# Will this change to a Trainium2 kernel pass its check?

The kernel runs 3 model parts in a row (lintf, moonenc, read2) on the 8 cores of one Trainium2 chip. It is written with Tile and Bass and kept as a source tree under src/, which a build step joins into one file. The check builds it, runs it in the instruction-level simulator with the race detector on, and compares the outputs with a reference. The source before the change passes.

## The change

~~~diff
--- a/src/moonenc/attend.py
+++ b/src/moonenc/attend.py
@@ -3,25 +3,24 @@
 from src.moonenc import config as C
 def heads(K, l):
     pe, act, dve, M, T = K.pe, K.act, K.dve, K.m, K.mm
-    x = M.qkvA
+    x, pe0 = M.qkvA, l * C.PE_B
     pe.wait_ge(T.land_qkv[l], 16)
-    k0, k1, q = (banks.half(K.pairs, n)[:52] for n in (4, 5, 6))
-    for n, out in enumerate((k0, k1)):
-        mm.turn(pe, K.c.ident, [(out[:, i * P : (i + 1) * P], x[:, 3 * n + i, 52:104]) for i in range(3)]).then_inc(T.peB, 1)
-    mm.turn(pe, K.c.ident, [(q[:, i * P : (i + 1) * P], x[:, i, 0:52]) for i in range(6)]).then_inc(T.peB, 1)
-    dve.wait_ge(T.peB, l * C.PE_B + 1)
-    dve.tensor_copy(M.kT[:52, :384], k0[:, :384]).then_inc(T.dvB, 1)
-    act.wait_ge(T.peB, l * C.PE_B + 2)
+    k0, k1, q0, q1 = (banks.half(K.pairs, n)[:52] for n in (4, 5, 7, 6))
+    for out, tiles, cols in ((k0, range(3), slice(52, 104)), (k1, range(3, 6), slice(52, 104)), (q0, range(1), slice(0, 52)), (q1, range(1, 6), slice(0, 52))):
+        pairs = [(out[:, n * P : (n + 1) * P], x[:, i, cols]) for n, i in enumerate(tiles)]
+        mm.turn(pe, K.c.ident, pairs).then_inc(T.peB, 1)
+    act.wait_ge(T.peB, pe0 + 2)
     act.activation(M.kT[:52, 384:], k1[:, :384], AF.Copy).then_inc(T.acB, 1)
-    dve.wait_ge(T.peB, l * C.PE_B + 3)
-    dve.tensor_copy(M.qT[:52], q[:, :768]).then_inc(T.dvB, 1)
+    for n, (dst, src) in enumerate(((M.kT[:52, :384], k0[:, :384]), (M.qT[:52, :P], q0[:, :P]), (M.qT[:52, P:], q1[:, : 5 * P]))):
+        dve.wait_ge(T.peB, pe0 + (1, 3, 4)[n])
+        dve.tensor_copy(dst, src).then_inc(T.dvB, 1)
 def moved(l, i):
     on_act = sum(t <= i for t in C.ON_ACT)
     return l * len(C.ON_ACT) + on_act, l * (6 - len(C.ON_ACT)) + i + 1 - on_act
 def scores(K, l, i):
     pe, M, T = K.pe, K.m, K.mm
-    if i == 0:
-        pe.wait_ge(T.dvB, l * C.DV_B + 2)
+    if i < 2:
+        pe.wait_ge(T.dvB, l * C.DV_B + 2 + i)
         pe.wait_ge(T.acB, l * C.AC_B + 1)
     if i >= 2:
         pe.wait_ge(T.ex, 6 * l + i - 1)
@@ -71,16 +70,15 @@
     dve.wait_ge(T.ex, 6 * l + 6)
     dve.reciprocal(M.rs[:], M.rs[:]).then_inc(T.dvB, 1)
     dve.wait_ge(T.va, 6 * l + 6)
-    dve.wait_ge(T.dvB, l * C.DV_B + 3)
+    dve.wait_ge(T.dvB, l * C.DV_B + 4)
     out = banks.bank(K.pairs, 6)[:, :312].rearrange("p (i e) -> p i e", e=52)
     dve.tensor_tensor(M.mix[:], out, M.rs[:].unsqueeze(2).to_broadcast([P, 6, 52]), OP.mult).then_inc(T.dvB, 1)
-    pool.wait_ge(T.dvB, l * C.DV_B + 4)
+    pool.wait_ge(T.dvB, l * C.DV_B + 5)
     exchange.scatter(pool, M.mixA[:], M.mix[:], T.land_mix[l], getattr(T, f"out_mix{l}"), "R (S r) i e -> S (i r) R e", r=16)
 def run(K, l):
     def spin(count):
         warm.spin(K.pe, K.c.ident, banks.bank(K.pairs, 7), count)
     heads(K, l)
-    spin(1)
     for i in range(2):
         scores(K, l, i)
         row_max(K, l, i)
--- a/src/moonenc/config.py
+++ b/src/moonenc/config.py
@@ -7,6 +7,6 @@
 GAIN, VEC = 32, 32
 ROW = 64
 PE_A, AC_A, DV_A, PO_A = 5, 5, 12, 1
-PE_B, AC_B, DV_B = 3, 1, 4
+PE_B, AC_B, DV_B = 4, 1, 5
 PE_C, AC_C, DV_C, PO_C = 8, 5, 9, 1
 
--- a/src/moonenc/program.py
+++ b/src/moonenc/program.py
@@ -34,21 +34,23 @@
         project.turn_by_position(K, l)
         if l == 0:
             late.window(K, LC.LATE_WINDOWS[1])
+            spin(4, 5)
             late.send(K, 0)
             late.wait_all(K, K.pe, LC.LATE_WINDOWS[1].stop)
         else:
             fill.window(K, WINDOWS[2])
+            spin(4, 2)
             fill.wait_all(K, K.pe, WINDOWS[2].stop)
         attend.run(K, l)
         if l == 0:
             late.window(K, LC.LATE_WINDOWS[2])
-            mlp.merge(K, l, lambda: late.window(K, LC.LATE_WINDOWS[3]))
+            mlp.merge(K, l, lambda: (late.window(K, LC.LATE_WINDOWS[3]), spin(0, 3)))
             late.send(K, 1)
             late.wait_all(K, K.pe, 12)
         else:
             fill.window(K, WINDOWS[3])
             late.total(K, 1)
-            mlp.merge(K, l, lambda: (fill.window(K, WINDOWS[4]), K.pe.wait_ge(K.lm.y, 3)))
+            mlp.merge(K, l, lambda: (fill.window(K, WINDOWS[4]), spin(0, 2), K.pe.wait_ge(K.lm.y, 3)))
             fill.wait_all(K, K.pe, WINDOWS[4].stop)
         mlp.hidden(K, l)
         mlp.second(K, l)
--- a/src/read2/program.py
+++ b/src/read2/program.py
@@ -1,9 +1,11 @@
+from src.common import banks, warm
 from src.read2 import combine, fill, mlp, readout
 from src.read2.config import WINDOWS
 def enter(K):
     K.dve.wait_ge(K.mm.dvC, 18)
     mlp.enter(K)
     fill.window(K, WINDOWS[5])
+    warm.spin(K.pe, K.c.ident, banks.bank(K.pairs, 4), 5)
     mlp.hidden(K)
     mlp.partial(K)
     fill.window(K, WINDOWS[6])
~~~

## Review

The diff splits the query transposes in heads over two pair halves, 7 and 6, drops spin(1) in run and raises PE_B and DV_B. Read from the hunk of src/moonenc/attend.py: which banks, waits and later writers does the file hold around heads and scores?

~~~text
$ cat -n src/moonenc/attend.py | sed -n '1,80p'
1	from src.common import banks, exchange, mm, softmax, warm
2	from src.common.names import AF, OP, P
3	from src.moonenc import config as C
4	def heads(K, l):
5	    pe, act, dve, M, T = K.pe, K.act, K.dve, K.m, K.mm
6	    x = M.qkvA
7	    pe.wait_ge(T.land_qkv[l], 16)
8	    k0, k1, q = (banks.half(K.pairs, n)[:52] for n in (4, 5, 6))
9	    for n, out in enumerate((k0, k1)):
10	        mm.turn(pe, K.c.ident, [(out[:, i * P : (i + 1) * P], x[:, 3 * n + i, 52:104]) for i in range(3)]).then_inc(T.peB, 1)
11	    mm.turn(pe, K.c.ident, [(q[:, i * P : (i + 1) * P], x[:, i, 0:52]) for i in range(6)]).then_inc(T.peB, 1)
12	    dve.wait_ge(T.peB, l * C.PE_B + 1)
13	    dve.tensor_copy(M.kT[:52, :384], k0[:, :384]).then_inc(T.dvB, 1)
14	    act.wait_ge(T.peB, l * C.PE_B + 2)
15	    act.activation(M.kT[:52, 384:], k1[:, :384], AF.Copy).then_inc(T.acB, 1)
16	    dve.wait_ge(T.peB, l * C.PE_B + 3)
17	    dve.tensor_copy(M.qT[:52], q[:, :768]).then_inc(T.dvB, 1)
18	def moved(l, i):
19	    on_act = sum(t <= i for t in C.ON_ACT)
20	    return l * len(C.ON_ACT) + on_act, l * (6 - len(C.ON_ACT)) + i + 1 - on_act
21	def scores(K, l, i):
22	    pe, M, T = K.pe, K.m, K.mm
23	    if i == 0:
24	        pe.wait_ge(T.dvB, l * C.DV_B + 2)
25	        pe.wait_ge(T.acB, l * C.AC_B + 1)
26	    if i >= 2:
27	        pe.wait_ge(T.ex, 6 * l + i - 1)
28	    for n in range(2):
29	        out = K.pairs[i % 2][:, n, :384]
30	        last = pe.matmul(out, M.qT[:, i * P : (i + 1) * P], M.kT[:, n * 384 : (n + 1) * 384], start=True, stop=True)
31	    last.then_inc(T.sc, 1)
32	def row_max(K, l, i):
33	    K.dve.wait_ge(K.mm.sc, 6 * l + i + 1)
34	    softmax.minus_max(K.dve, K.m.nm[:, i : i + 1], K.pairs[i % 2][:, :, :384]).then_inc(K.mm.mx, 1)
35	def weights(K, l, i):
36	    act, M, T = K.act, K.m, K.mm
37	    act.wait_ge(T.mx, 6 * l + i + 1)
38	    if i >= 2:
39	        act.wait_ge(T.tn, 6 * l + i - 1)
40	    pr = M.pr[:, i % 2, :].rearrange("p (n k) -> p n k", n=2)
41	    softmax.exps(act, pr, K.pairs[i % 2][:, :, :384], M.nm[:, i : i + 1], M.rs[:, i : i + 1]).then_inc(T.ex, 1)
42	def turned(K, l, i):
43	    pe, T = K.pe, K.mm
44	    pe.wait_ge(T.ex, 6 * l + i + 1)
45	    if i >= 2:
46	        a, d = moved(l, i - 2)
47	        pe.wait_ge(T.eva, a)
48	        pe.wait_ge(T.evd, d)
49	    out = banks.half(K.pairs, 4 + i % 2)
50	    pr = K.m.pr[:, i % 2, :]
51	    mm.turn(pe, K.c.ident, [(out[:, t * P : (t + 1) * P], pr[:, t * P : (t + 1) * P]) for t in range(6)]).then_inc(T.tn, 1)
52	def out_of_psum(K, l, i):
53	    T, src, dst = K.mm, banks.half(K.pairs, 4 + i % 2)[:, :768], K.m.pT[:, i % 2].rearrange("p t q -> p (t q)")
54	    engine = K.act if i in C.ON_ACT else K.dve
55	    engine.wait_ge(T.tn, 6 * l + i + 1)
56	    if i >= 2:
57	        engine.wait_ge(T.va, 6 * l + i - 1)
58	    if i in C.ON_ACT:
59	        K.act.activation(dst, src, AF.Copy).then_inc(T.eva, 1)
60	    else:
61	        K.dve.tensor_copy(dst, src).then_inc(T.evd, 1)
62	def values(K, l, i):
63	    pe, M, T = K.pe, K.m, K.mm
64	    a, d = moved(l, i)
65	    pe.wait_ge(T.eva, a)
66	    pe.wait_ge(T.evd, d)
67	    out = banks.bank(K.pairs, 6)[:, i * 52 : (i + 1) * 52]
68	    mm.chain(pe, out, [(M.pT[:, i % 2, t, :], M.qkvA[:, t, 104:156]) for t in range(6)]).then_inc(T.va, 1)
69	def divided(K, l):
70	    dve, pool, M, T = K.dve, K.pool, K.m, K.mm
71	    dve.wait_ge(T.ex, 6 * l + 6)
72	    dve.reciprocal(M.rs[:], M.rs[:]).then_inc(T.dvB, 1)
73	    dve.wait_ge(T.va, 6 * l + 6)
74	    dve.wait_ge(T.dvB, l * C.DV_B + 3)
75	    out = banks.bank(K.pairs, 6)[:, :312].rearrange("p (i e) -> p i e", e=52)
76	    dve.tensor_tensor(M.mix[:], out, M.rs[:].unsqueeze(2).to_broadcast([P, 6, 52]), OP.mult).then_inc(T.dvB, 1)
77	    pool.wait_ge(T.dvB, l * C.DV_B + 4)
78	    exchange.scatter(pool, M.mixA[:], M.mix[:], T.land_mix[l], getattr(T, f"out_mix{l}"), "R (S r) i e -> S (i r) R e", r=16)
79	def run(K, l):
80	    def spin(count):
~~~

Those lines showed halves 4, 5 and 6 for heads, half 4 and 5 again in turned, bank 6 in values, and the start of the spin helper; the rest of run was cut off. From banks and warm in line 1 and the program hunks: how are half and bank defined, where is spin defined, and who else calls them in src/?

~~~text
$ grep -rnE 'def half|def bank|def spin|return .*pairs|spin\(|banks\.(bank|half)\(' src
src/schedule.py:52:    return [t[:] for t in found + K.pairs], [t[:] for t in own + both if t is not K.r.finA]
src/common/warm.py:2:def spin(pe, ident, bank, count):
src/common/banks.py:4:def bank(pairs, k):
src/common/banks.py:5:    return pairs[k // 2][:, k % 2, :]
src/common/banks.py:6:def half(pairs, k):
src/common/banks.py:7:    return pairs[k // 2][:, k % 2, :].bitcast(BF)
src/moonenc/mlp.py:15:    out = banks.half(K.pairs, 0)
src/moonenc/mlp.py:20:    warm.spin(pe, K.c.ident, banks.bank(K.pairs, 6), 1)
src/moonenc/mlp.py:22:    acc = banks.bank(K.pairs, 1)[: C.OWN, : C.D]
src/moonenc/mlp.py:34:    warm.spin(pe, K.c.ident, banks.bank(K.pairs, 6), 1)
src/moonenc/mlp.py:39:        acc = banks.bank(K.pairs, 4 + g)
src/moonenc/mlp.py:54:    acc = banks.bank(K.pairs, 0)[: C.OWN, : C.D]
src/moonenc/project.py:19:        mm.chain(pe, banks.bank(K.pairs, 2 + n)[: C.OWN, : C.D], [(M.hT[:, b, :], M.w[name][:, b, :]) for b in range(C.KB)]).then_inc(T.peA, 1)
src/moonenc/project.py:27:    v = banks.bank(K.pairs, 4)[: C.OWN, : C.D].rearrange("p (h e) -> p h e", e=C.E)
src/moonenc/normed.py:22:        bank = banks.half(K.pairs, 2 * pair + n)
src/moonenc/normed.py:26:        bank = banks.half(K.pairs, 2 * pair + n)
src/moonenc/attend.py:8:    k0, k1, q = (banks.half(K.pairs, n)[:52] for n in (4, 5, 6))
src/moonenc/attend.py:49:    out = banks.half(K.pairs, 4 + i % 2)
src/moonenc/attend.py:53:    T, src, dst = K.mm, banks.half(K.pairs, 4 + i % 2)[:, :768], K.m.pT[:, i % 2].rearrange("p t q -> p (t q)")
src/moonenc/attend.py:67:    out = banks.bank(K.pairs, 6)[:, i * 52 : (i + 1) * 52]
src/moonenc/attend.py:75:    out = banks.bank(K.pairs, 6)[:, :312].rearrange("p (i e) -> p i e", e=52)
src/moonenc/attend.py:80:    def spin(count):
src/moonenc/attend.py:81:        warm.spin(K.pe, K.c.ident, banks.bank(K.pairs, 7), count)
src/moonenc/attend.py:83:    spin(1)
src/moonenc/attend.py:87:    spin(3)
src/moonenc/program.py:15:    def spin(bank, count):
src/moonenc/program.py:16:        warm.spin(K.pe, K.c.ident, banks.bank(K.pairs, bank), count)
src/moonenc/program.py:30:            spin(4, 3)
src/moonenc/program.py:32:        spin(4, 2)
src/read2/readout.py:7:    a, b = (banks.half(K.pairs, n) for n in (2, 3))
src/read2/readout.py:52:    out = banks.half(K.pairs, 4 + g % 2)
src/read2/mlp.py:37:    turned = [banks.half(K.pairs, n)[: C.KP, :384] for n in range(2)]
src/read2/mlp.py:48:    acc = banks.bank(K.pairs, 2)
src/read2/mlp.py:58:    out = banks.half(K.pairs, 3)[: C.KP, :256]
src/read2/mlp.py:68:        acc = banks.bank(K.pairs, 4 + n)[:, : C.HALF]
src/read2/fill.py:15:        out = banks.half(K.pairs, C.FILL[u][0])
src/read2/fill.py:27:        src = banks.half(K.pairs, C.FILL[u][0])
src/read2/combine.py:23:    out = banks.bank(K.pairs, 2)[:, : C.OWN]
src/read2/combine.py:33:        acc = banks.bank(K.pairs, n)[: C.OWN, : C.HALF]
src/lintf/norm1.py:10:    psum = banks.half(K.pairs, 3)
(83 lines in all)
~~~

The first read of src/moonenc/attend.py stopped at line 80 inside run, so the order of the loop and the spins in it was not shown. From the hunk that removes spin(1): in which order do scores, turned and values run after heads, and which spins on bank 7 remain?

~~~text
$ cat -n src/moonenc/attend.py | sed -n '79,110p'
79	def run(K, l):
80	    def spin(count):
81	        warm.spin(K.pe, K.c.ident, banks.bank(K.pairs, 7), count)
82	    heads(K, l)
83	    spin(1)
84	    for i in range(2):
85	        scores(K, l, i)
86	        row_max(K, l, i)
87	    spin(3)
88	    for i in range(C.TILES):
89	        weights(K, l, i)
90	        if i and i - 1 in C.ON_ACT:
91	            out_of_psum(K, l, i - 1)
92	        if i + 2 < C.TILES:
93	            scores(K, l, i + 2)
94	            row_max(K, l, i + 2)
95	        turned(K, l, i)
96	        if i not in C.ON_ACT:
97	            out_of_psum(K, l, i)
98	        if i:
99	            values(K, l, i - 1)
100	    values(K, l, C.TILES - 1)
101	    divided(K, l)
102	    K.act.preload_act_table(AF.Gelu_apprx_tanh)
~~~

Line 87 keeps spin(3) on bank 7 after scores 0 and 1, so the new q0 in half 7 depends on the waits in scores. Open hazards: earlier readers of banks 7 and 4, bank 0 inside mlp.merge, bank 4 in read2, and counts on dvB and peB. From the hunks of src/moonenc/program.py: what precedes and follows each new spin?

~~~text
$ cat -n src/moonenc/program.py | sed -n '1,64p'
1	from src.common import banks, warm
2	from src.lintf import config as LC
3	from src.lintf import late
4	from src.moonenc import attend, mlp, normed, project
5	from src.moonenc import config as C
6	from src.read2 import fill
7	from src.read2.config import WINDOWS
8	def prepare(K):
9	    K.pool.memset(K.m.hM[96:, 3, :], 1.0).then_inc(K.mm.vec, 1)
10	    for n, t in enumerate((K.m.qT, K.m.kT)):
11	        K.pool.wait_ge(K.mm.vec, 3 + n)
12	        K.pool.memset(t[:], 0.0).then_inc(K.mm.vec, 1)
13	def run(K):
14	    M, T = K.m, K.mm
15	    def spin(bank, count):
16	        warm.spin(K.pe, K.c.ident, banks.bank(K.pairs, bank), count)
17	    for n, sends in (("ready", 1), ("mix", 1), ("h", 4), ("p", 4)):
18	        K.pool.wait_ge(getattr(K.lm, "out_" + n), 16 * sends)
19	    K.pool.sem_inc(T.vec, 1)
20	    for e in (K.pe, K.act, K.dve):
21	        e.wait_ge(T.vec, 6)
22	    fill.wait_all(K, K.pe, WINDOWS[0].stop)
23	    for l in range(2):
24	        K.dve.wait_ge(K.lm.y if l == 0 else T.dvC, 1 if l == 0 else C.DV_C)
25	        normed.rows(K, M.x0 if l == 0 else M.x[:], T.dvA, T.poA, l * C.PO_A, l * C.DV_A)
26	        if l == 0:
27	            late.window(K, LC.LATE_WINDOWS[0])
28	        else:
29	            fill.window(K, WINDOWS[1])
30	            spin(4, 3)
31	        normed.turned(K, M.hT, C.GAIN + 2 * l, 0, T.peA, T.acA, T.dvA, l * C.PE_A, l * C.AC_A, l * C.DV_A)
32	        spin(4, 2)
33	        project.sums(K, l)
34	        project.turn_by_position(K, l)
35	        if l == 0:
36	            late.window(K, LC.LATE_WINDOWS[1])
37	            late.send(K, 0)
38	            late.wait_all(K, K.pe, LC.LATE_WINDOWS[1].stop)
39	        else:
40	            fill.window(K, WINDOWS[2])
41	            fill.wait_all(K, K.pe, WINDOWS[2].stop)
42	        attend.run(K, l)
43	        if l == 0:
44	            late.window(K, LC.LATE_WINDOWS[2])
45	            mlp.merge(K, l, lambda: late.window(K, LC.LATE_WINDOWS[3]))
46	            late.send(K, 1)
47	            late.wait_all(K, K.pe, 12)
48	        else:
49	            fill.window(K, WINDOWS[3])
50	            late.total(K, 1)
51	            mlp.merge(K, l, lambda: (fill.window(K, WINDOWS[4]), K.pe.wait_ge(K.lm.y, 3)))
52	            fill.wait_all(K, K.pe, WINDOWS[4].stop)
53	        mlp.hidden(K, l)
54	        mlp.second(K, l)
~~~

The definition of spin stands at src/common/warm.py line 2 and bank at src/common/banks.py line 4; the mlp.merge hunk passes spins on bank 0 and src/moonenc/mlp.py line 15 takes half 0. From that grep: where in merge does the lambda run relative to the writes and reads of bank 0, and what does hidden read of bank 4?

~~~text
$ cat -n src/moonenc/mlp.py | sed -n '1,70p'
1	from src.common import banks, mm, warm
2	from src.common.names import AF, OP, P
3	from src.common.stream import RING
4	from src.moonenc import config as C
5	from src.moonenc import normed
6	from src.order import N
7	def wait_load(K, name):
8	    n = N["m." + name]
9	    K.pe.wait_ge(K.ring[n % RING], 16 * (n // RING + 1))
10	def merge(K, l, meanwhile):
11	    pe, dve, M, T = K.pe, K.dve, K.m, K.mm
12	    pe0, dv0 = l * C.PE_C, l * C.DV_C
13	    pe.wait_ge(T.land_mix[l], 16)
14	    x = M.mixA[:].rearrange("p s e -> p (s e)").rearrange("p (c b) -> p b c", b=4)
15	    out = banks.half(K.pairs, 0)
16	    mm.turn(pe, K.c.ident, [(out[: C.KP, b * C.OWN : (b + 1) * C.OWN], x[:, b, :]) for b in range(4)]).then_inc(T.peC, 1)
17	    dve.wait_ge(T.peC, pe0 + 1)
18	    dve.tensor_copy(M.mT[:].rearrange("p b t -> p (b t)"), out[: C.KP, : 4 * C.OWN]).then_inc(T.dvC, 1)
19	    wait_load(K, f"wo{l}")
20	    warm.spin(pe, K.c.ident, banks.bank(K.pairs, 6), 1)
21	    pe.wait_ge(T.dvC, dv0 + 1)
22	    acc = banks.bank(K.pairs, 1)[: C.OWN, : C.D]
23	    mm.chain(pe, acc, [(M.mT[:, b, :], M.w["o"][:, b, :]) for b in range(C.KB)]).then_inc(T.peC, 1)
24	    dve.wait_ge(T.peC, pe0 + 2)
25	    dve.tensor_tensor(M.x[:], acc, M.x0 if l == 0 else M.x[:], OP.add).then_inc(T.dvC, 1)
26	    dve.wait_ge(T.dvC, dv0 + 2)
27	    meanwhile()
28	    normed.rows(K, M.x[:], T.dvC, T.poC, l * C.PO_C, dv0 + 2)
29	    normed.turned(K, M.hM, C.GAIN + 2 * l + 1, 1, T.peC, T.acC, T.dvC, pe0 + 2, l * C.AC_C, dv0 + 2)
30	def hidden(K, l):
31	    pe, act, M, T = K.pe, K.act, K.m, K.mm
32	    wait_load(K, f"up{l}")
33	    wait_load(K, f"b_up{l}")
34	    warm.spin(pe, K.c.ident, banks.bank(K.pairs, 6), 1)
35	    pe.wait_ge(T.dvC, l * C.DV_C + 8)
36	    pe.wait_ge(T.acC, l * C.AC_C + 2)
37	    m = 0
38	    for g, count in enumerate(C.UP):
39	        acc = banks.bank(K.pairs, 4 + g)
40	        for n in range(count):
41	            pairs = []
42	            for b in range(C.KB):
43	                k = C.KP + (b == C.KB - 1)
44	                pairs.append((M.up[:k, b, :].rearrange("p (c m) -> p m c", m=C.HB)[:, m + n, :], M.hM[:k, b, :]))
45	            last = mm.chain(pe, acc[:, n * C.OWN : (n + 1) * C.OWN], pairs)
46	        last.then_inc(T.peC, 1)
47	        act.wait_ge(T.peC, l * C.PE_C + 5 + g)
48	        dst = M.hid[:, m : m + count, :].rearrange("p m t -> p (m t)")
49	        act.activation(dst, acc[:, : count * C.OWN], AF.Gelu_apprx_tanh).then_inc(T.acC, 1)
50	        m += count
51	    act.preload_act_table(AF.Exp)
52	def second(K, l):
53	    pe, dve, M, T = K.pe, K.dve, K.m, K.mm
54	    acc = banks.bank(K.pairs, 0)[: C.OWN, : C.D]
55	    row = slice(C.ROW, C.ROW + 1)
56	    wait_load(K, "b_dn")
57	    mm.chain(pe, acc, [(K.c.ones[row, : C.OWN], K.c.rows[row, l * C.D : (l + 1) * C.D])], stop=False)
58	    wait_load(K, f"dn{l}")
59	    m = 0
60	    for g, count in enumerate(C.UP):
61	        pe.wait_ge(T.acC, l * C.AC_C + 3 + g)
62	        last = mm.chain(pe, acc, [(M.hid[:, m + n, :], M.dn[:, m + n, :]) for n in range(count)], start=False, stop=g == 2)
63	        m += count
64	    last.then_inc(T.peC, 1)
65	    dve.wait_ge(T.peC, l * C.PE_C + 8)
66	    dve.tensor_tensor(M.x[:] if l == 0 else M.y[:], acc, M.x[:], OP.add).then_inc(T.dvC, 1)
~~~

The grep showed bank 4 in project at src/moonenc/project.py line 27, and the new spin(4, 5) and spin(4, 2) overwrite bank 4 before heads. From that grep line: who writes and reads bank 4 in project, and does PE wait for that reader before turn_by_position ends?

~~~text
$ cat -n src/moonenc/project.py | sed -n '1,70p'
1	from src.common import banks, exchange, mm
2	from src.common.names import AF, OP
3	from src.common.stream import RING
4	from src.moonenc import config as C
5	from src.order import N
6	def tables(K):
7	    pool, c, M = K.pool, K.c, K.mm
8	    for n in ("cos", "sin"):
9	        pool.wait_ge(K.ring[N["m." + n] % RING], 16 * (N["m." + n] // RING + 1))
10	    pool.tensor_scalar(c.turn[:, 0], c.turn_raw[:], C.SCALE, None, OP.mult).then_inc(M.vec, 1)
11	    pool.tensor_copy(c.turn[:, 1], c.turn_raw[:]).then_inc(M.vec, 1)
12	def sums(K, l):
13	    pe, M, T = K.pe, K.m, K.mm
14	    pe.wait_ge(T.dvA, l * C.DV_A + 6)
15	    pe.wait_ge(T.acA, l * C.AC_A + 2)
16	    for n, name in enumerate("qkv"):
17	        load = N[f"m.w{name}{l}"]
18	        pe.wait_ge(K.ring[load % RING], 16 * (load // RING + 1))
19	        mm.chain(pe, banks.bank(K.pairs, 2 + n)[: C.OWN, : C.D], [(M.hT[:, b, :], M.w[name][:, b, :]) for b in range(C.KB)]).then_inc(T.peA, 1)
20	def turn_by_position(K, l):
21	    act, dve, pool, M, T = K.act, K.dve, K.pool, K.m, K.mm
22	    pe0, ac0, dv0 = l * C.PE_A, l * C.AC_A, l * C.DV_A
23	    qk = K.pairs[1][: C.OWN, :, : C.D].rearrange("p t (h e) -> p t h e", e=C.E)
24	    for n in range(2):
25	        act.wait_ge(T.peA, pe0 + 3 + n)
26	        act.activation(M.qkv[:, :, n, 32:], qk[:, n, :, 32:], AF.Copy, scale=C.SCALE if n == 0 else 1.0).then_inc(T.acA, 1)
27	    v = banks.bank(K.pairs, 4)[: C.OWN, : C.D].rearrange("p (h e) -> p h e", e=C.E)
28	    act.wait_ge(T.peA, pe0 + 5)
29	    act.activation(M.qkv[:, :, 2, :], v, AF.Copy).then_inc(T.acA, 1)
30	    src = qk[:, :, :, :32].rearrange("p t h (m two) -> p two t h m", two=2)
31	    dst = M.qkv[:, :, 0:2, :32].rearrange("p h t (m two) -> p two t h m", two=2)
32	    cos, sin = (K.c.turn[:, :, n, :].unsqueeze(2).to_broadcast([C.OWN, 2, 8, 16]) for n in range(2))
33	    dve.wait_ge(T.vec, 2)
34	    dve.wait_ge(T.acA, ac0 + 4)
35	    for n, (part, table) in enumerate(((0, cos), (1, sin), (1, cos), (0, sin))):
36	        dve.tensor_tensor(M.tmp[:, n], src[:, part], table, OP.mult).then_inc(T.dvA, 1)
37	    for n, op in enumerate((OP.subtract, OP.add)):
38	        dve.wait_ge(T.dvA, dv0 + 8 + 2 * n)
39	        dve.tensor_tensor(dst[:, n], M.tmp[:, 2 * n], M.tmp[:, 2 * n + 1], op).then_inc(T.dvA, 1)
40	    pool.wait_ge(T.dvA, dv0 + 12)
41	    pool.wait_ge(T.acA, ac0 + 5)
42	    src = M.qkv[:].rearrange("p h t e -> p h (t e)")
43	    exchange.scatter(pool, M.qkvA[:], src, T.land_qkv[l], getattr(T, f"out_qkv{l}"), "R (i r) S c -> S (R r) i c", r=16)
~~~

The grep named the definition of spin at src/common/warm.py line 2 and of half at src/common/banks.py line 6, without the body of spin. From there: what instruction does spin issue, and into how much of the bank?

~~~text
$ grep -rnE . src/common/warm.py
1:from src.common.names import P
2:def spin(pe, ident, bank, count):
3:    out = bank.rearrange("p (n c) -> p n c", c=P)
4:    rhs = ident[:].unsqueeze(1).to_broadcast([P, 4, P])
5:    for _ in range(count):
6:        pe.matmul(out, ident[:], rhs, start=True, stop=True)
~~~

The printed lines of heads and scores use the counts PE_B and DV_B, which the diff raises to 4 and 5. From the config hunk: does any other line of src/ add to or wait on peB, dvB or acB, or use these constants with an old fixed number?

~~~text
$ grep -rnE 'peB|dvB|acB|PE_B|DV_B|AC_B|K\.pairs =|pairs=' src
src/moonenc/config.py:10:PE_B, AC_B, DV_B = 3, 1, 4
src/moonenc/plan.py:35:NAMES = ("peA", "acA", "dvA", "poA", "peB", "acB", "dvB", "sc", "mx", "ex", "tn", "evd", "eva", "va", "peC", "acC", "dvC", "poC", "vec")
src/moonenc/attend.py:10:        mm.turn(pe, K.c.ident, [(out[:, i * P : (i + 1) * P], x[:, 3 * n + i, 52:104]) for i in range(3)]).then_inc(T.peB, 1)
src/moonenc/attend.py:11:    mm.turn(pe, K.c.ident, [(q[:, i * P : (i + 1) * P], x[:, i, 0:52]) for i in range(6)]).then_inc(T.peB, 1)
src/moonenc/attend.py:12:    dve.wait_ge(T.peB, l * C.PE_B + 1)
src/moonenc/attend.py:13:    dve.tensor_copy(M.kT[:52, :384], k0[:, :384]).then_inc(T.dvB, 1)
src/moonenc/attend.py:14:    act.wait_ge(T.peB, l * C.PE_B + 2)
src/moonenc/attend.py:15:    act.activation(M.kT[:52, 384:], k1[:, :384], AF.Copy).then_inc(T.acB, 1)
src/moonenc/attend.py:16:    dve.wait_ge(T.peB, l * C.PE_B + 3)
src/moonenc/attend.py:17:    dve.tensor_copy(M.qT[:52], q[:, :768]).then_inc(T.dvB, 1)
src/moonenc/attend.py:24:        pe.wait_ge(T.dvB, l * C.DV_B + 2)
src/moonenc/attend.py:25:        pe.wait_ge(T.acB, l * C.AC_B + 1)
src/moonenc/attend.py:72:    dve.reciprocal(M.rs[:], M.rs[:]).then_inc(T.dvB, 1)
src/moonenc/attend.py:74:    dve.wait_ge(T.dvB, l * C.DV_B + 3)
src/moonenc/attend.py:76:    dve.tensor_tensor(M.mix[:], out, M.rs[:].unsqueeze(2).to_broadcast([P, 6, 52]), OP.mult).then_inc(T.dvB, 1)
src/moonenc/attend.py:77:    pool.wait_ge(T.dvB, l * C.DV_B + 4)
~~~

warm.spin issues plain matmuls with no wait and writes the whole bank. ACT reads v from bank 4 at src/moonenc/project.py line 29, and spin(4, 5) follows late.window; on PE and ACT that window alone stands between. From late.window in the hunk: does PE in that window wait on anything that ACT issues after line 29?

~~~text
$ cat -n src/lintf/late.py | sed -n '1,80p'
1	from src.common import banks, exchange, gaps, mm
2	from src.common.names import AF, OP, P
3	from src.lintf import config as C
4	def columns(n):
5	    return slice(C.NEXT + C.LATE_N * n, C.NEXT + C.LATE_N * (n + 1))
6	def window(K, units):
7	    pe, act, dve, L, M = K.pe, K.act, K.dve, K.l, K.lm
8	    for u in units:
9	        i, at = u // 2, columns(u % 2)
10	        gaps.wait_bank(pe, M.bd, M.ba, C.LATE, u)
11	        acc = banks.bank(K.pairs, C.LATE[u][0])[:, : C.LATE_N]
12	        mm.chain(pe, acc, [(L.hid[:, m, i * P : (i + 1) * P], L.wd[:, m, at]) for m in range(4)]).then_inc(M.bp, 1)
13	        if C.LATE[u][1] == "dve":
14	            dve.wait_ge(M.bp, u + 1)
15	            dve.tensor_copy(L.part[:, i, at], acc).then_inc(M.bd, 1)
16	        else:
17	            act.wait_ge(M.bp, u + 1)
18	            act.activation(L.part[:, i, at], acc, AF.Copy).then_inc(M.ba, 1)
19	def send(K, half):
20	    pool, L, M = K.pool, K.l, K.lm
21	    pool.wait_ge(K.mm.land_qkv0, 16)
22	    gaps.wait_all(pool, M.bd, M.ba, C.LATE, 6 * half + 6)
23	    tiles, at = slice(3 * half, 3 * half + 3), slice(C.NEXT, C.D)
24	    mark = M.land_b1 if half else M.land_b0
25	    exchange.scatter(pool, L.got[:, tiles, at], L.part[:, tiles, at], mark, M.out_b, "R (S r) i c -> S (R r) i c", r=16)
26	def total(K, pair):
27	    pe, dve, L, M, c = K.pe, K.dve, K.l, K.lm, K.c
28	    pe.wait_ge(M.land_b0, 16)
29	    pe.wait_ge(M.land_b1, 16)
30	    row = slice(C.ROW_D, C.ROW_D + 1)
31	    for n in range(2):
32	        at = columns(n)
33	        pairs = [(c.ones[row, :96], c.rows[row, at])] + [(c.pick[:, 80 - 16 * i : 176 - 16 * i], L.got[:, i, at]) for i in range(6)]
34	        acc = banks.bank(K.pairs, 2 * pair + n)[:96, : C.LATE_N]
35	        mm.chain(pe, acc, pairs).then_inc(M.bs, 1)
36	        dve.wait_ge(M.bs, n + 1)
37	        dve.tensor_tensor(L.y[:, at], acc, L.x2[:, at], OP.add).then_inc(M.y, 1)
38	def wait_all(K, engine, units):
39	    gaps.wait_all(engine, K.lm.bd, K.lm.ba, C.LATE, units)
~~~

In layer 1 the new spin(4, 2) follows fill.window, and src/read2/fill.py lines 15 and 27 take banks from C.FILL. From that earlier grep: which engine reads a filled bank, and does PE wait before it reuses it?

~~~text
$ cat -n src/read2/fill.py | sed -n '1,60p'
1	from src.common import banks, gaps, mm
2	from src.common.names import AF, P
3	from src.common.stream import RING
4	from src.read2 import config as C
5	from src.order import N
6	def wait_all(K, engine, units):
7	    gaps.wait_all(engine, K.rm.fd, K.rm.fa, C.FILL, units)
8	def turns(K, units):
9	    pe, R = K.pe, K.r
10	    for u in units:
11	        g, b = (u // 4, u % 4) if u < 24 else (u - 24, 4)
12	        gaps.wait_bank(pe, K.rm.fd, K.rm.fa, C.FILL, u)
13	        load = N[f"r.tab{g}"]
14	        pe.wait_ge(K.ring[load % RING], 16 * (load // RING + 1))
15	        out = banks.half(K.pairs, C.FILL[u][0])
16	        if b < 4:
17	            pairs = [(out[:, t * P : (t + 1) * P], R.tab[:, g * C.TILES + t, b * P : (b + 1) * P]) for t in range(C.TILES)]
18	        else:
19	            pairs = [(out[64 * (t // 4) : 64 * (t // 4) + 64, (t % 4) * P : (t % 4 + 1) * P], R.tab[:, g * C.TILES + t, 512:]) for t in range(C.TILES)]
20	        mm.turn(pe, K.c.ident, pairs).then_inc(K.rm.fp, 1)
21	def out(K, units, engine):
22	    R = K.r
23	    for u in units:
24	        if C.FILL[u][1] != engine:
25	            continue
26	        g, b = (u // 4, u % 4) if u < 24 else (u - 24, 4)
27	        src = banks.half(K.pairs, C.FILL[u][0])
28	        dst, src = (R.tabT[:, C.SLOT[g], b, :], src) if b < 4 else (R.tab4[:, g, :], src[:, :512])
29	        if engine == "dve":
30	            K.dve.wait_ge(K.rm.fp, u + 1)
31	            K.dve.tensor_copy(dst, src).then_inc(K.rm.fd, 1)
32	        else:
33	            K.act.wait_ge(K.rm.fp, u + 1)
34	            K.act.activation(dst, src, AF.Copy).then_inc(K.rm.fa, 1)
35	def window(K, units):
36	    turns(K, units)
37	    out(K, units, "act")
38	    out(K, units, "dve")
~~~

The grep of peB, dvB and acB showed attend.py as their place of increments and waits, with increments in heads and divided and waits in heads, scores and divided. From WINDOWS, LATE_WINDOWS and C.FILL in printed lines: where do they stand, and which units lie in each late window, on which banks?

~~~text
$ grep -rnE 'FILL|WINDOWS|BANKS?\b|LATE|FILLS|ON_ACT|DONE|UNITS' src
src/schedule.py:17:from src.read2.config import FILL
src/schedule.py:65:        fill.wait_all(K, K.pool, len(FILL))
src/moonenc/config.py:6:ON_ACT = (1, 4)
src/moonenc/attend.py:19:    on_act = sum(t <= i for t in C.ON_ACT)
src/moonenc/attend.py:20:    return l * len(C.ON_ACT) + on_act, l * (6 - len(C.ON_ACT)) + i + 1 - on_act
src/moonenc/attend.py:54:    engine = K.act if i in C.ON_ACT else K.dve
src/moonenc/attend.py:58:    if i in C.ON_ACT:
src/moonenc/attend.py:90:        if i and i - 1 in C.ON_ACT:
src/moonenc/attend.py:96:        if i not in C.ON_ACT:
src/moonenc/program.py:7:from src.read2.config import WINDOWS
src/moonenc/program.py:22:    fill.wait_all(K, K.pe, WINDOWS[0].stop)
src/moonenc/program.py:27:            late.window(K, LC.LATE_WINDOWS[0])
src/moonenc/program.py:29:            fill.window(K, WINDOWS[1])
src/moonenc/program.py:36:            late.window(K, LC.LATE_WINDOWS[1])
src/moonenc/program.py:38:            late.wait_all(K, K.pe, LC.LATE_WINDOWS[1].stop)
src/moonenc/program.py:40:            fill.window(K, WINDOWS[2])
src/moonenc/program.py:41:            fill.wait_all(K, K.pe, WINDOWS[2].stop)
src/moonenc/program.py:44:            late.window(K, LC.LATE_WINDOWS[2])
src/moonenc/program.py:45:            mlp.merge(K, l, lambda: late.window(K, LC.LATE_WINDOWS[3]))
src/moonenc/program.py:49:            fill.window(K, WINDOWS[3])
src/moonenc/program.py:51:            mlp.merge(K, l, lambda: (fill.window(K, WINDOWS[4]), K.pe.wait_ge(K.lm.y, 3)))
src/moonenc/program.py:52:            fill.wait_all(K, K.pe, WINDOWS[4].stop)
src/read2/config.py:6:_WINDOWS = (
src/read2/config.py:13:FILL = sum(_WINDOWS, ())
src/read2/config.py:14:_ENDS = [sum(map(len, _WINDOWS[: n + 1])) for n in range(len(_WINDOWS))]
src/read2/config.py:15:WINDOWS = [range(end - len(w), end) for w, end in zip(_WINDOWS, _ENDS)]
src/read2/fill.py:7:    gaps.wait_all(engine, K.rm.fd, K.rm.fa, C.FILL, units)
src/read2/fill.py:12:        gaps.wait_bank(pe, K.rm.fd, K.rm.fa, C.FILL, u)
src/read2/fill.py:15:        out = banks.half(K.pairs, C.FILL[u][0])
src/read2/fill.py:24:        if C.FILL[u][1] != engine:
src/read2/fill.py:27:        src = banks.half(K.pairs, C.FILL[u][0])
src/read2/program.py:2:from src.read2.config import WINDOWS
src/read2/program.py:6:    fill.window(K, WINDOWS[5])
src/read2/program.py:9:    fill.window(K, WINDOWS[6])
src/read2/program.py:12:    fill.window(K, WINDOWS[7])
src/lintf/config.py:6:NEXT, LATE_N = 416, 304
src/lintf/config.py:7:LATE = ((5, "act"), (7, "act"), (6, "act"), (5, "act"), (7, "dve"), (6, "act"), (5, "dve"), (7, "dve"), (4, "act"), (5, "dve"), (7, "act"), (6, "act"))
src/lintf/config.py:8:LATE_WINDOWS = (range(0, 3), range(3, 7), range(7, 10), range(10, 12))
src/lintf/project.py:6:BANKS = ((4, 5, 6), (7, 4, 5))
src/lintf/project.py:16:    q, k, v = (banks.bank(K.pairs, b)[:, : C.HALF] for b in BANKS[g])
(52 lines in all)
~~~

For layer 0, src/lintf/config.py lines 7 and 8 put units 3 to 6 in the window, with unit 3 on bank 5 by ACT and unit 6 again on bank 5. From src/read2/config.py lines 6 to 15: which banks do FILL windows 2, 4 and 5 use, and is any of them bank 4 or bank 0 or a reused bank read by ACT?

~~~text
$ cat -n src/read2/config.py | sed -n '1,30p'
1	D, WIDE, EXTRA, HID, OWN, EPS = 576, 416, 160, 192, 16, 1e-6
2	KB, KP = 6, 96
3	GROUPS, TILES = 6, 8
4	HALF = 288
5	SLOT = (1, 2, 3, 0, 4, 5)
6	_WINDOWS = (
7	    ((5, "act"), (6, "dve"), (5, "act")),
8	    ((5, "act"), (7, "act")), ((5, "act"), (7, "dve"), (6, "dve"), (5, "act"), (7, "dve"), (6, "act")), ((4, "act"),),
9	    ((5, "act"), (7, "act"), (6, "act")),
10	    ((5, "act"), (7, "act"), (6, "act"), (5, "dve"), (7, "dve"), (6, "dve")), ((6, "act"), (7, "dve"), (6, "act"), (7, "dve")),
11	    ((6, "act"), (7, "dve"), (6, "act"), (7, "dve"), (6, "act")),
12	)
13	FILL = sum(_WINDOWS, ())
14	_ENDS = [sum(map(len, _WINDOWS[: n + 1])) for n in range(len(_WINDOWS))]
15	WINDOWS = [range(end - len(w), end) for w, end in zip(_WINDOWS, _ENDS)]
~~~

FILL window 2 holds banks 5, 7, 6, 5, 7, 6; its first and fourth units share bank 5, the first read by ACT. Windows 4 and 5 hold banks 5, 6 and 7, neither 0 nor 4. The body of gaps.wait_bank and ACT's in-order completion were not read and stay open. The question left: does that chain order ACT's read of v before spin on bank 4?

## Verdict

1. The change splits the query transposes over halves 7 and 6, raises PE_B to 4 and DV_B to 5, drops spin(1), and adds spins on banks 4 and 0.
2. Counts: heads adds four to peB; DVE adds three copies, reciprocal and product, five to dvB. The grep shows increments of both in attend.py. scores 0 waits for kT and q0 (2), scores 1 for q1 (3), divided for 4 and 5.
3. Half 7: spin(3) at attend.py 87 follows scores 1, so q0 was read. Bank 7's window readers are covered by wait_all before attend.run. values on bank 6 also follow the wait for q1.
4. Bank 0: merge line 21 waits for DVE's copy before the lambda; second writes later on PE. LATE and FILL list no bank 0.
5. Bank 4 in read2: second line 61 waits for Gelu's read; window 5 uses banks 5 to 7.
6. Heaviest: spin on bank 4 after project.py 29, where ACT reads v. Formerly land_qkv guarded it. Now late unit 6 reuses bank 5 after unit 3, which ACT copies after v; in layer 1 the fourth unit of FILL window 2 likewise follows the first. wait_bank likely makes PE wait for that copy, and ACT in order puts v earlier.
7. Open: the body of wait_bank, the detector's view of ACT order, and read2's mlp.enter. They are weighed as likely safe.

Forecast: passes.

## The check

~~~text
tile_stack_lintf_moonenc_read2.py: 41 modules, 1647 lines
Relative error of output 0 in the simulator: 3.094e-03
Relative error of output 1 in the simulator: 3.559e-03
Relative error of output 2 in the simulator: 8.994e-03
1 passed
~~~

## What the pass rests on

The run passed, with relative errors below 1e-2; it does not show why bank 4 was safe. The verdict left the body of gaps.wait_bank open, called at src/lintf/late.py line 10. From that call: on which earlier unit does PE wait before it reuses a bank?

~~~text
$ grep -rnE . src/common/gaps.py
1:def moved(table, u):
2:    engine = table[u][1]
3:    return engine, sum(e == engine for _, e in table[: u + 1])
4:def wait_out(engine, dve_mark, act_mark, table, u):
5:    by, count = moved(table, u)
6:    engine.wait_ge(dve_mark if by == "dve" else act_mark, count)
7:def wait_all(engine, dve_mark, act_mark, table, units):
8:    for by, mark in (("dve", dve_mark), ("act", act_mark)):
9:        engine.wait_ge(mark, sum(e == by for _, e in table[:units]))
10:def wait_bank(engine, dve_mark, act_mark, table, u):
11:    before = [w for w in range(u) if table[w][0] == table[u][0]]
12:    if before:
13:        wait_out(engine, dve_mark, act_mark, table, before[-1])
~~~

The output of the run, one pass, gave no answer on the order of lines in the changed file. From the hunk of src/moonenc/program.py: at which lines do spin(4, 5) and spin(4, 2) now stand beside late.window and fill.window?

~~~text
$ cat -n src/moonenc/program.py | sed -n '30,56p'
30	            spin(4, 3)
31	        normed.turned(K, M.hT, C.GAIN + 2 * l, 0, T.peA, T.acA, T.dvA, l * C.PE_A, l * C.AC_A, l * C.DV_A)
32	        spin(4, 2)
33	        project.sums(K, l)
34	        project.turn_by_position(K, l)
35	        if l == 0:
36	            late.window(K, LC.LATE_WINDOWS[1])
37	            spin(4, 5)
38	            late.send(K, 0)
39	            late.wait_all(K, K.pe, LC.LATE_WINDOWS[1].stop)
40	        else:
41	            fill.window(K, WINDOWS[2])
42	            spin(4, 2)
43	            fill.wait_all(K, K.pe, WINDOWS[2].stop)
44	        attend.run(K, l)
45	        if l == 0:
46	            late.window(K, LC.LATE_WINDOWS[2])
47	            mlp.merge(K, l, lambda: (late.window(K, LC.LATE_WINDOWS[3]), spin(0, 3)))
48	            late.send(K, 1)
49	            late.wait_all(K, K.pe, 12)
50	        else:
51	            fill.window(K, WINDOWS[3])
52	            late.total(K, 1)
53	            mlp.merge(K, l, lambda: (fill.window(K, WINDOWS[4]), spin(0, 2), K.pe.wait_ge(K.lm.y, 3)))
54	            fill.wait_all(K, K.pe, WINDOWS[4].stop)
55	        mlp.hidden(K, l)
56	        mlp.second(K, l)
~~~

src/common/gaps.py lines 10 to 13 answer the question: PE waits for the last earlier unit of the same bank. By src/lintf/config.py lines 7 and 8, unit 6 on bank 5 waits for unit 3, the fourth ACT copy. src/moonenc/program.py line 37 has spin(4, 5) after that window. What does the check report when the spin stands before it?

In layer 0, spin(4, 5) overwrites bank 4, from which ACT copies v at src/moonenc/project.py line 29. The spin has no wait of its own. late.window stands ahead of it, and there PE waits at unit 6 for ACT's copy of unit 3, which ACT issues after the copy of v. With the spin ahead of the window, PE passes from the chain for v straight to the spin, and nothing orders its writes after ACT's read of v. The race detector should report bank 4.

~~~diff
--- a/src/moonenc/program.py
+++ b/src/moonenc/program.py
@@ -33,8 +33,8 @@
         project.sums(K, l)
         project.turn_by_position(K, l)
         if l == 0:
+            spin(4, 5)
             late.window(K, LC.LATE_WINDOWS[1])
-            spin(4, 5)
             late.send(K, 0)
             late.wait_all(K, K.pe, LC.LATE_WINDOWS[1].stop)
         else:
~~~

The build should succeed and the run should stop with a RaceCondition between PE's spin matmul, from src/common/warm.py line 6, and ACT's read of v at src/moonenc/project.py line 29 in layer 0.

~~~text
tile_stack_lintf_moonenc_read2.py: 41 modules, 1647 lines
E   concourse.bass_interp.WorkerRaceCondition: Worker process crashed during simulation: 1 (exit code 1), 2 (exit code 1), 3 (exit code 1), 4 (exit code 1), 5 (exit code 1), 6 (exit code 1), 7 (exit code 1), 8 (exit code 1)
E   Worker 1 raised bass_rust.PsumBankConflict: PSUM bank conflict (core 0): Activation READ(pair2) and the earlier PE WRITE(pair2) both use PSUM bank 4, partitions 0-31, and nothing orders them: the earlier instruction is PE instruction #495 and engine Activation is only synchronized with PE instructions through #493. Two engines may not access one 2048-byte PSUM bank within the same 32-partition quadrant at the same time, reads included and whether or not their bytes overlap (here partitions 0-127 on PE and 0-95 on Activation): the bank is one single-ported RAM per partition and the hardware does not arbitrate. On trn2 the NEFF runs to completion and NRT reports TRAINIUM_NC_ERROR_TYPE_PSUM_COLLISION (NRT_EXEC_COMPLETED_WITH_ERR, code 1004), a colliding read can return corrupted data and a colliding Activation or DVE write is mostly dropped; measured for every pairing of a PE write, an Activation read or write and a DVE read or write in one block, clean across quadrants and across banks. Order the two with a semaphore wait, or put them on different banks. (neuron-cc's scheduler fenc
E   Prior Instruction I-1265 :  PE Matmult out=[dt.float32@pair2_set:[[1024, 128], [1, 512]]] in=[dt.bfloat16@timed_kernel/c_ident_94_set:[[128, 128], [0, 4], [1, 128]], dt.bfloat16@timed_kernel/c_ident_94_set:[[128, 128], [1, 128]]] start_tensor_calc=True stop_tensor_calc=True tile_size=(128, 128) tile_position=(0, 0)  layer=timed_kernel
E   Current Instruction I-1250 : ACT Activation wait:S[m_peA]>=5 out=[dt.bfloat16@timed_kernel/m_qkv_150_set+104:[[1248, 96], [156, 8], [1, 52]]] in=[dt.float32@pair2_set:[[1024, 96], [1, 416]], 0, 1, 0] func=ActivationFunctionType.Copy  update:S[m_acA]++1 layer=timed_kernel
E   Prior WRITE AP: PhysicalAccessPattern(ap=[[1024, 128], [1, 512]], offset=0, dtype=dt.float32, dynamic_ap_info=None, memref='pair2', memsetref='pair2_set', shape_register=None, bass_ap=None)
E   Current READ AP: PhysicalAccessPattern(ap=[[1024, 96], [1, 416]], offset=0, dtype=dt.float32, dynamic_ap_info=None, memref='pair2', memsetref='pair2_set', shape_register=None, bass_ap=None)
E   Prior Instruction Traceback:
E     File "test_sim_stack_lintf_moonenc_read2.py", line 1161, in test_tile_stack_lintf_moonenc_read2
E       _rtest()
E     File "test_sim_stack_lintf_moonenc_read2.py", line 867, in test_tile_stack_lintf_moonenc_read2
E       _ret = tile_stack_lintf_moonenc_read2_kernel(tc, ins, outs)
E     File "src/main.py:12, in tile_stack_lintf_moonenc_read2_kernel
E       schedule__run(tc, ins, outs)
E     File "src/schedule.py:62, in schedule__run
E       moonenc_program__run(K)
E     File "src/moonenc/program.py:36, in moonenc_program__run
E       spin(4, 5)
E     File "src/moonenc/program.py:16, in spin
E       common_warm__spin(K.pe, K.c.ident, common_banks__bank(K.pairs, bank), count)
E     File "src/common/warm.py:6, in common_warm__spin
E       pe.matmul(out, ident[:], rhs, start=True, stop=True)
E   Current Instruction Traceback:
E     File "test_sim_stack_lintf_moonenc_read2.py", line 1161, in test_tile_stack_lintf_moonenc_read2
E       _rtest()
E     File "test_sim_stack_lintf_moonenc_read2.py", line 867, in test_tile_stack_lintf_moonenc_read2
E       _ret = tile_stack_lintf_moonenc_read2_kernel(tc, ins, outs)
E     File "src/main.py:12, in tile_stack_lintf_moonenc_read2_kernel
E       schedule__run(tc, ins, outs)
E     File "src/schedule.py:62, in schedule__run
E       moonenc_program__run(K)
E     File "src/moonenc/program.py:34, in moonenc_program__run
E       moonenc_project__turn_by_position(K, l)
E     File "src/moonenc/project.py:29, in moonenc_project__turn_by_position
E       act.activation(M.qkv[:, :, 2, :], v, common_names__AF.Copy).then_inc(T.acA, 1)
E   (The other workers' errors are in this exception's `raised`, and on stderr.)
1 failed
~~~

## Why

In layer 0, spin(4, 5) at src/moonenc/program.py line 37 overwrites PSUM bank 4, which ACT reads for v at src/moonenc/project.py line 29; the spin itself waits for nothing. In late.window before it, unit 6 reuses bank 5, so gaps.wait_bank holds PE until ba reaches 4; ACT issues that fourth copy, unit 3's, after reading v. The changed kernel passed; with the spin ahead of the window, the run failed with a PsumBankConflict on bank 4 between the spin and ACT's read of v. The runs do not isolate unit 6's wait within the window, nor the other new spins.

In layer 0 of these versions, PE's next write to bank 4 after the chain for v held behind a PE wait on an ACT copy issued after the read of v, and failed without such a wait.

Read before the verdict: src/moonenc/attend.py:1-80, src/moonenc/attend.py:79-110, src/moonenc/program.py:1-64, src/moonenc/mlp.py:1-70, src/moonenc/project.py:1-70, src/lintf/late.py:1-80, src/read2/fill.py:1-60, src/read2/config.py:1-30.
